# Will this change to a Trainium2 kernel pass its check?

The kernel runs 3 model parts in a row (bertl, olmo1, exaone) on the 8 cores of one Trainium2 chip. It is written with Tile and Bass and kept as a source tree under src/, which a build step joins into one file. The check builds it, runs it in the instruction-level simulator with the race detector on, and compares the outputs with a reference. The source before the change passes.

## The change

~~~diff
--- a/src/olmo1/attend.py
+++ b/src/olmo1/attend.py
@@ -85,7 +85,7 @@
         end(ends, soft.copied, bank[4])
         end(ends, soft.recip, t["o_sm"])
         end(ends, kept, bank[2])
-        end(ends, turned, t["o_rope"], t["o_cst"])
+        end(ends, turned, t["o_rope"], t["o_turn"], t["o_cst"])
         end(ends, scaled, t["o_mixT0"], t["o_r"], bank[6])
 def rest(k):
     t, made = k.t, k.pe[3]
@@ -111,7 +111,7 @@
             qkv.turn(k, 1, h, bank[3 + 2 * h], h, turned, (made.sem, 1 + h))
         end(ends, made, t["swap"])
         end(ends, raw, t["o_v"], bank[7])
-        end(ends, turned, t["o_rope"], t["o_cst"], t["o_qk0"], t["o_qk1"], bank[3], bank[5])
+        end(ends, turned, t["o_rope"], t["o_turn"], t["o_cst"], t["o_qk0"], t["o_qk1"], bank[3], bank[5])
 class Late:
     def __init__(self, k, i):
         self.k, self.i = k, i
--- a/src/olmo1/plan.py
+++ b/src/olmo1/plan.py
@@ -8,7 +8,7 @@
     rows += [("o_cst", 194 * KB, (P, 2, 512), BF, "o_enter", "o_qkv")]
     rows += [("o_n0", 96 * KB, (P, 512), BF, "b_close", "o_enter"), *((f"o_nt{i}", 97 * KB + 512 * i, (P, 256), BF, "b_close", "o_enter") for i in range(2))]
     rows += [(f"o_ng{i}", (175 + 4 * i) * KB, (P, 8, 256), BF, "o_enter", "o_qkv") for i in range(2)]
-    rows += [("o_rope", 77 * KB, (P, 4, 2, 256), BF, "o_qkv", "o_attend")]
+    rows += [("o_rope", 67 * KB, (P, 2, 2, 256), BF, "o_qkv", "o_out"), ("o_turn", 95 * KB, (P, 2, 2, 256), BF, "o_qkv", "o_out")]
     rows += [(f"o_qk{h}", (188 + 2 * h) * KB, (P, 2, 512), BF, "o_qkv", "o_attend") for h in range(2)]
     rows += [("o_v", 192 * KB, (P, 4, 256), BF, "o_qkv", "o_attend")]
     rows += [("o_p", 184 * KB, (P, 2, 2, 512), BF, "o_attend", "o_attend"), ("o_pT0", 163 * KB, (P, 2, 2, 512), BF, "o_attend", "o_attend"), ("o_pT1", 139 * KB, (P, 2, 2, 512), BF, "o_out", "o_out")]
--- a/src/olmo1/qkv.py
+++ b/src/olmo1/qkv.py
@@ -22,7 +22,7 @@
 def turn(k, g, h, bank, ring, count, swapped):
     nc, t = k.nc, k.t
     cos, sin = (t["o_cst"][:, i, 256 * g : 256 * g + 256].unsqueeze(1).to_broadcast([P, 2, 256]) for i in (0, 1))
-    a, b = t["o_rope"][:, 2, :, :], t["o_rope"][:, 3, :, :]
+    a, b = t["o_turn"][:, 0, :, :], t["o_turn"][:, 1, :, :]
     count.up(nc.vector.tensor_tensor(a, t["o_rope"][:, ring, :, :], cos, ALU.mult))
     nc.vector.wait_ge(*swapped)
     count.up(nc.vector.tensor_tensor(b, bank[:].rearrange("p (n c) -> p n c", n=2), sin, ALU.mult))
--- a/src/schedule.py
+++ b/src/schedule.py
@@ -106,8 +106,8 @@
         b_close.norm(k, "B")
         o_attend.second(k)
         late[2].score()
-        e_loads.past(k, "k", 2, 4, gate=(k.pe[0], 1))
-        o_loads.hidden(k, "u", range(8))
+        o_loads.hidden(k, "u", range(8), gate=(k.pe[0], 1))
+        e_loads.past(k, "k", 2, 4)
         o_loads.down(k, 2, 8)
         o_ffn.gates(k, 0, 1)
         late[2].turn()
@@ -121,22 +121,21 @@
         o_out.project(k, "B")
         scatter(m, 1, got["B"], out["B"])
     y0 = {n: k.nc.dram_tensor(f"y0{n}", [8, 128, g.width], BF) for n, g in GROUPS}
-    o_ffn.gates(k, 5, 7)
-    e_keys.run(k, 4, 8)
-    o_ffn.gates(k, 7, 8)
+    o_ffn.gates(k, 5, 8)
     e_attend.clear(k)
-    o_ffn.ups(k, 0, 3)
+    o_ffn.ups(k, 0, 1)
     o_out.add(k, "B")
     o_loads.down(k, 0, 2)
     e_loads.queries(k)
-    e_loads.past(k, "v", 0, 4)
-    with meeting(k, [t["o_hgB"]]) as m:
-        o_ffn.ups(k, 3, 4)
+    with meeting(k, [t["o_hgB"]], "b") as m:
+        o_ffn.ups(k, 1, 2)
         o_out.norm(k, "B")
-        o_ffn.ups(k, 4, 6)
+        o_ffn.ups(k, 2, 3)
         o_out.flip(k, "B")
         gather(m, 0, t["o_hgB"][:], t["o_htB"][:])
-        o_ffn.ups(k, 6, 8)
+    e_keys.run(k, 4, 8)
+    e_loads.past(k, "v", 0, 4)
+    o_ffn.ups(k, 3, 8)
     with meeting(k, list(y0.values()), "y0") as m:
         for i, n in enumerate("AB"):
             gather(m, i, y0[n][:, :, :], t[f"b_y0{n}"][:])
~~~

## Review

The change moves o_rope, adds o_turn, reorders loads and e_keys.run, and names a meeting "b". What order of phases does LIFE in src/schedule.py hold?

~~~text
$ cat -n src/schedule.py | sed -n '1,80p'
1	from src.bertl import attend as b_attend, close as b_close, ffn as b_ffn, flip as b_flip, loads as b_loads, out as b_out
2	from src.bertl import plan as b_plan
3	from src.bertl.config import A, B, GROUPS, pieces
4	from src.common import consts
5	from src.common.base import BF
6	from src.common.exchange import gather, gather_rows, meeting, scatter
7	from src.common.first import Stores
8	from src.common.warm import bridge
9	from src.exaone import attend as e_attend, ffn as e_ffn, keys as e_keys, loads as e_loads, out as e_out
10	from src.exaone import plan as e_plan, qkv as e_qkv
11	from src.olmo1 import attend as o_attend, close as o_close, enter as o_enter, ffn as o_ffn, fold as o_fold, loads as o_loads, out as o_out
12	from src.olmo1 import plan as o_plan, qkv as o_qkv, tables as o_tables
13	from src.olmo1.config import PARTS
14	LIFE = ["start", "b_flip", "b_qkv", "b_attend", "b_out", "b_up", "b_down", "b_close", "o_enter", "o_qkv", "o_attend", "o_out", "e_keys"]
15	LIFE += ["o_ffnA", "o_closeA", "e_qkv", "e_attend", "e_flip", "e_mix", "e_out", "e_norm", "e_ffn", "e_close", "o_upB", "o_downB", "o_closeB", "end"]
16	def place(k, arena):
17	    for table in (consts.table("start", "end"), b_plan.table(), o_plan.table(), e_plan.table()):
18	        arena.place(table, LIFE)
19	def run(k):
20	    bertl(k)
21	    olmo1(k)
22	    group_b(k)
23	def bertl(k):
24	    t = k.t
25	    b_loads.first(k)
26	    k.stores = Stores(k)
27	    consts.make(k.nc, t)
28	    b_loads.vectors(k)
29	    o_loads.first(k)
30	    e_loads.first(k)
31	    e_qkv.tables(k)
32	    b_loads.hidden(k, gate=(k.pe[2], 3))
33	    b_loads.own(k)
34	    o_loads.projections(k, "q")
35	    bridge(k, 7, 14)
36	    b_flip.run(k)
37	    out, got = ({n: [t[f"b_{x}{p}"] for p in pieces(n)] for n in "AB"} for x in "sg")
38	    with meeting(k, [*got["A"], *got["B"], *(t[f"b_xg{c}"] for c in ("A0", "A1", "B0"))], sems=5) as m:
39	        b_attend.run(k)
40	        b_out.project(k, "A")
41	        scatter(m, 0, got["A"], out["A"])
42	        b_out.project(k, "B")
43	        scatter(m, 1, got["B"], out["B"])
44	        o_tables.columns(k)
45	        b_out.spread(k, ("g_a", "b_a"))
46	        b_out.residual(k)
47	        e_loads.past(k, "k", 0, 1, gate=(k.pe[0], 1))
48	        bridge(k, 5, 8)
49	        b_out.add(k, "A")
50	        b_out.norm(k, "A", A)
51	        b_out.add(k, "B")
52	        b_out.flip(k, "A", A)
53	        for i in range(2):
54	            gather(m, 2 + i, t[f"b_xgA{i}"][:], t[f"b_x1tA{i}"][:])
55	        b_out.norm(k, "B", B)
56	        b_out.flip(k, "B", B)
57	        gather(m, 4, t["b_xgB0"][:], t["b_x1tB0"][:])
58	    b_out.spread(k, ("g_m", "b_m"))
59	    o_fold.run(k, "q")
60	    bridge(k, 3, 6)
61	    o_loads.projections(k, "kv", gate=(k.pe[1], 1))
62	    e_loads.past(k, "k", 1, 2)
63	    with meeting(k, [*got["A"], t["o_ng0"], t["o_ng1"]], sems=4) as m:
64	        b_ffn.up(k, "A", 0)
65	        b_ffn.up(k, "A", 1)
66	        for i in range(2):
67	            b_ffn.down(k, "A", 4 * i, 4 * i + 4)
68	            scatter(m, i, got["A"][2 * i : 2 * i + 2], out["A"][2 * i : 2 * i + 2])
69	        b_ffn.up(k, "B", 0)
70	        o_loads.output(k, gate=(k.pe[3], 1))
71	        b_close.add(k, "A")
72	        b_ffn.down(k, "B", 0, 1)
73	        b_close.norm(k, "A")
74	        b_ffn.down(k, "B", 1, 3)
75	        o_enter.norm(k)
76	        b_ffn.down(k, "B", 3, 4)
77	        o_enter.flip(k)
78	        for i in range(2):
79	            gather(m, 2 + i, t[f"o_ng{i}"][:], t[f"o_nt{i}"][:])
80	    o_fold.run(k, "k")
~~~

Lines 14-15 of src/schedule.py give LIFE, in which o_out stands after o_attend and before e_keys. Which rows of src/olmo1/plan.py share 67-69 KB and 95-97 KB with the new o_rope and o_turn?

~~~text
$ cat -n src/olmo1/plan.py | sed -n '1,60p'
1	from src.common.arena import KB
2	from src.common.base import BF, F32, P
3	def table():
4	    rows = [(f"o_raw{n}", at * KB, (P, 16, 256), BF, first, "o_qkv") for n, at, first in (("q", 155, "start"), ("k", 139, "b_up"), ("v", 147, "b_up"))]
5	    rows += [("o_fold", 163 * KB, (P, 4, 256), F32, "b_out", "b_down")]
6	    rows += [(f"o_cs{i}", (9 + i) * KB, (P, 4, P), BF, "start", "o_enter") for i in range(2)]
7	    rows += [("vec_a", 11 * KB, (P, 4, 4), BF, "start", "b_flip"), ("cols", 205 * KB + 512, (P, 16), F32, "b_flip", "b_down")]
8	    rows += [("o_cst", 194 * KB, (P, 2, 512), BF, "o_enter", "o_qkv")]
9	    rows += [("o_n0", 96 * KB, (P, 512), BF, "b_close", "o_enter"), *((f"o_nt{i}", 97 * KB + 512 * i, (P, 256), BF, "b_close", "o_enter") for i in range(2))]
10	    rows += [(f"o_ng{i}", (175 + 4 * i) * KB, (P, 8, 256), BF, "o_enter", "o_qkv") for i in range(2)]
11	    rows += [("o_rope", 77 * KB, (P, 4, 2, 256), BF, "o_qkv", "o_attend")]
12	    rows += [(f"o_qk{h}", (188 + 2 * h) * KB, (P, 2, 512), BF, "o_qkv", "o_attend") for h in range(2)]
13	    rows += [("o_v", 192 * KB, (P, 4, 256), BF, "o_qkv", "o_attend")]
14	    rows += [("o_p", 184 * KB, (P, 2, 2, 512), BF, "o_attend", "o_attend"), ("o_pT0", 163 * KB, (P, 2, 2, 512), BF, "o_attend", "o_attend"), ("o_pT1", 139 * KB, (P, 2, 2, 512), BF, "o_out", "o_out")]
15	    rows += [(f"o_mixT{i}", (198 + i) * KB, (P, 2, 256), BF, "o_attend", "o_out") for i in range(2)]
16	    rows += [("o_r", 201 * KB, (P, 2, 256), BF, "o_attend", "o_attend")]
17	    rows += [("o_sm", 205 * KB + 704, (P, 2, 4), F32, "o_attend", "o_attend"), ("o_inv", 205 * KB + 736, (P, 2, 2), BF, "o_attend", "o_attend")]
18	    rows += [("o_st0", 205 * KB + 768, (P, 12), F32, "b_close", "o_enter")]
19	    rows += [("o_wo", 131 * KB, (P, 2, 2048), BF, "b_out", "o_out")]
20	    for n, x, at in (("A", "s", (123, 127)), ("A", "g", (107, 111)), ("B", "s", (147, 151)), ("B", "g", (99, 103))):
21	        rows += [(f"o_{x}{n}{h}", at[h] * KB, (P, 2048), BF, "o_attend", "o_out") for h in range(2)]
22	    rows += [(f"o_wg{i}", (35 + 4 * i) * KB, (P, 2, 1024), BF, "o_qkv", "o_upB") for i in range(8)]
23	    rows += [(f"o_wu{i}", (67 + 4 * i) * KB, (P, 2, 1024), BF, "o_ffnA", "o_upB") for i in range(8)]
24	    rows += [(f"o_wd{j}", (99 + 4 * j) * KB, (P, 2048), BF, "o_ffnA", "o_downB") for j in range(8)]
25	    rows += [("o_gm", 183 * KB, (P, 512), BF, "o_attend", "o_out"), ("o_vec", 200 * KB, (4, 512), BF, "o_qkv", "o_out"), ("o_hid", 131 * KB, (P, 8, 256), BF, "o_ffnA", "o_downB")]
26	    rows += [("o_u", 196 * KB, (P, 512), F32, "o_out", "e_keys")]
27	    rows += [("o_sgA", 163 * KB, (P, 8, 256), BF, "o_ffnA", "o_ffnA")]
28	    rows += [("o_sg", 163 * KB, (P, 2, 256), BF, "o_closeA", "o_upB")]
29	    for i, n in enumerate("AB"):
30	        rows += [
31	            (f"o_yd{n}", (202 + i) * KB, (P, 512), BF, "o_enter", "o_out"),
32	            (f"o_x1{n}", (175 + 2 * i) * KB, (P, 512), F32, "o_out", "o_close" + n),
33	            (f"o_h2{n}", (179 + i) * KB, (P, 512), BF, "o_out", "o_ffnA"),
34	            (f"o_ht{n}", (181 + i) * KB, (P, 512), BF, "o_out", "o_ffnA"),
35	            (f"o_hg{n}", (184 if i else 167) * KB, (P, 8, 512), BF, "e_keys" if i else "o_out", "o_upB" if i else "o_ffnA"),
36	            (f"o_st{n}", 205 * KB + 832 + 64 * i, (P, 12), F32, "o_out", "o_out"),
37	        ]
38	    rows += [("o_y1A", 164 * KB, (P, 512), BF, "o_closeA", "end"), ("o_allA", 51 * KB, (P, 8, 512), BF, "o_downB", "end")]
39	    for i in range(3):
40	        rows += [(f"o_allB{i}", (59 + 8 * i) * KB, (P, 8, 512), BF, "o_downB", "end"), (f"o_y1B{i}", (83 + i) * KB, (P, 512), BF, "o_downB", "end")]
41	        for n, first, last in (("A", "o_ffnA", "o_closeA"), ("B", "o_downB", "o_closeB")):
42	            rows += [(f"o_d{x}{n}{h}{i}", (base + 4 * h + (0, 2, 3)[i]) * KB, (P, 512 if i else 1024), BF, first, last) for x, base in (("s", 135), ("g", 143)) for h in range(2)]
43	    return rows
~~~

Line 23 of src/olmo1/plan.py places o_wu0 at 67 KB and o_wu7 at 95 KB from o_ffnA, so the new o_rope and o_turn meet them; the old o_rope at 77 KB met o_wu2 and o_wu3. Hazards to settle: memory held by o_rope or o_turn, load queue order, the lost gate on past k, the named meeting, moved e_keys.run. Which engine and counters do the accesses to o_rope in src/olmo1/qkv.py use?

~~~text
$ cat -n src/olmo1/qkv.py | sed -n '1,60p'
1	from src.common.base import ACT, ALU, P
2	from src.olmo1.config import SCALE
3	TILES = [(4 * q + b, b * 64 + q * 32) for b in range(4) for q in range(2)]
4	def project(k, g, h, bank):
5	    for i, n in enumerate("qk"):
6	        for j, (kt, at) in enumerate(TILES):
7	            w, x = k.t[f"o_raw{n}"][:, kt, 128 * h : 128 * h + 128], k.t[f"o_ng{g}"][:, :, at : at + 32]
8	            ins = k.nc.tensor.matmul(bank[:, 256 * i : 256 * i + 256], w, x, start=not i and not j, stop=j == 7, skip_group_check=True)
9	    return ins
10	def values(k, g, v, bank):
11	    for j, (kt, at) in enumerate(TILES):
12	        for r in range(4):
13	            x = k.t[f"o_ng{g}"][:, 4 * v + r, at : at + 32]
14	            to = bank[32 * r : 32 * r + 32, v * 256 : v * 256 + 256]
15	            ins = k.nc.tensor.matmul(to, x, k.t["o_rawv"][:, kt, :], start=not v and not j, stop=j == 7, skip_group_check=True)
16	    return ins
17	def keep(k, bank, ring, count):
18	    for i, scale in enumerate((SCALE, 1.0)):
19	        count.up(k.nc.scalar.activation(k.t["o_rope"][:, ring, i, :], bank[:, 256 * i : 256 * i + 256], ACT.Copy, scale=scale))
20	def swap(k, bank, ring):
21	    return k.nc.tensor.matmul(bank[:], k.t["swap"][:], k.t["o_rope"][:, ring, :, :].rearrange("p n c -> p (n c)"), start=True, stop=True)
22	def turn(k, g, h, bank, ring, count, swapped):
23	    nc, t = k.nc, k.t
24	    cos, sin = (t["o_cst"][:, i, 256 * g : 256 * g + 256].unsqueeze(1).to_broadcast([P, 2, 256]) for i in (0, 1))
25	    a, b = t["o_rope"][:, 2, :, :], t["o_rope"][:, 3, :, :]
26	    count.up(nc.vector.tensor_tensor(a, t["o_rope"][:, ring, :, :], cos, ALU.mult))
27	    nc.vector.wait_ge(*swapped)
28	    count.up(nc.vector.tensor_tensor(b, bank[:].rearrange("p (n c) -> p n c", n=2), sin, ALU.mult))
29	    nc.vector.wait_ge(count.sem, count.n)
30	    return count.up(nc.vector.tensor_tensor(t[f"o_qk{h}"][:, :, 256 * g : 256 * g + 256], a, b, ALU.add))
~~~

The lines of src/olmo1/plan.py did not show how a tile is taken or released. Where are Arena, end and the placement of rows defined in the common files?

~~~text
$ grep -rnE '^(class|def|    def) ' src/common
src/common/first.py:1:class Stores:
src/common/first.py:2:    def __init__(self, k):
src/common/first.py:4:    def put(self, out, src):
src/common/warm.py:3:def fill(k, bank, n):
src/common/warm.py:9:def bridge(k, bank, n):
src/common/arena.py:4:class Arena:
src/common/arena.py:5:    def __init__(self, k, stack):
src/common/arena.py:10:    def place(self, table, life):
src/common/arena.py:19:def _product(shape):
src/common/shares.py:2:def by_core(x, n):
src/common/shares.py:4:def by_piece(x, n):
src/common/shares.py:6:def make(k, name, jobs, tensors, banks, by_act=False):
src/common/shares.py:22:def add(k, bank, tok, parts, width, pieces, begun, at=0):
src/common/stream.py:4:def slices(dst, src):
src/common/stream.py:13:class Stream:
src/common/stream.py:14:    def __init__(self, k):
src/common/stream.py:17:    def feed(self, name, loads, queue=None, gate=None):
src/common/stream.py:32:def by_four(w):
src/common/order.py:2:class Count:
src/common/order.py:3:    def __init__(self, tc, name):
src/common/order.py:5:    def up(self, ins, by=1):
src/common/order.py:9:class Kit:
src/common/order.py:10:    def __init__(self, tc, ins, outs):
src/common/order.py:17:    def section(self, name):
src/common/order.py:28:def end(ends, count, *tensors, at=None):
src/common/order.py:30:def after(engine, count):
src/common/rows.py:6:class Group:
src/common/rows.py:11:    def mean(self):
src/common/rows.py:13:def stats(k, z, g, tmp, bank, eps):
src/common/rows.py:32:def apply(k, out, z, mean, rstd, gain, bias, scratch):
src/common/rows.py:41:def flip(k, outs, src, banks, width, step=1):
src/common/consts.py:19:def table(first, last):
src/common/consts.py:21:def make(nc, t):
src/common/consts.py:22:    def fill(name, value):
src/common/consts.py:24:    def bands(name, steps, value):
src/common/consts.py:27:    def keep(name, pattern, op, value, base=0, mult=1):
src/common/vectors.py:3:def add(k, bank, rows, parts, width):
src/common/vectors.py:5:def spread(k, name, jobs, banks):
src/common/exchange.py:4:def meeting(k, recvs, stream=None, sems=None):
src/common/exchange.py:7:def scatter(cc, i, recvs, sends):
(53 lines in all)
~~~

Which rows of src/exaone/plan.py lie at 67-69 KB or 95-97 KB, and what memory do the moved e_keys and past tiles take?

~~~text
$ cat -n src/exaone/plan.py | sed -n '1,70p'
1	from src.common.arena import KB
2	from src.common.base import BF, F32, P
3	def table():
4	    rows = [("e_g", 2048, (P, 64), BF, "start", "b_flip"), ("e_cs", 2176, (P, 2, 32), BF, "start", "b_flip"), ("e_tab", 206 * KB + 512, (P, 2, 64), F32, "start", "e_qkv")]
5	    rows += [(f"e_kp{i}", (19 + 4 * i) * KB, (P, 4, 8, 64), BF, "b_up", "e_keys") for i in range(4)]
6	    rows += [(f"e_kT{i}", (3 + 4 * i) * KB, (P, 4, 512), BF, "e_keys", "e_attend") for i in range(4)]
7	    rows += [(f"e_vp{i}", (19 + 4 * i) * KB, (P, 4, 8, 64), BF, "o_ffnA", "e_mix") for i in range(4)]
8	    rows += [(f"e_w{n}", at * KB, (P, 16, m), BF, "o_ffnA", "e_qkv") for n, at, m in (("q", 151, 256), ("k", 159, 64), ("v", 161, 64))]
9	    rows += [(f"e_wo{i}", (192 + 4 * i) * KB, (P, 2048), BF, "o_ffnA", "e_out") for i in range(2)]
10	    rows += [("e_wg", 135 * KB, (P, 16, 512), BF, "e_qkv", "e_ffn"), *((f"e_wu{i}", (151 + 4 * i if i < 3 else 19) * KB, (P, 4, 512), BF, "e_attend" if i < 3 else "e_out", "e_ffn") for i in range(4))]
11	    rows += [(f"e_wd{i}", (3 + 4 * i) * KB, (P, 2048), BF, "e_flip", "e_close") for i in range(4)]
12	    rows += [("e_xr", 167 * KB, (P, 4, 512), BF, "o_closeA", "e_qkv"), ("e_parts0", 171 * KB, (P, 4, 512), BF, "o_closeA", "e_norm"), ("e_parts1", 167 * KB, (P, 4, 512), BF, "e_ffn", "e_close")]
13	    rows += [("e_x1", 175 * KB, (P, 512), F32, "e_qkv", "e_close"), ("e_y", 179 * KB, (P, 512), F32, "e_out", "e_close"), ("e_part", 181 * KB, (P, 512), BF, "e_out", "e_close")]
14	    rows += [(f"e_g{n}", (182 + i) * KB, (P, 512), BF, "o_closeA", "e_close") for i, n in enumerate("am")]
15	    rows += [("e_qb", 200 * KB, (P, 16, 32), BF, "o_ffnA", "e_attend"), ("e_xT", 201 * KB, (P, 17, 16), BF, "o_ffnA", "e_qkv")]
16	    rows += [("e_mT", 201 * KB + 544, (P, 2, 32), BF, "o_ffnA", "e_out"), ("e_hid", 201 * KB + 672, (P, 4, 32), BF, "o_ffnA", "e_close")]
17	    rows += [("e_kn", 201 * KB + 928, (P, 16), BF, "e_attend", "e_attend"), ("e_rs", 201 * KB + 960, (P, 2), F32, "e_qkv", "e_qkv")]
18	    rows += [("e_u", 202 * KB, (P, 2, 64), F32, "e_qkv", "e_qkv"), ("e_v", 202 * KB + 512, (P, 2, 64), F32, "e_qkv", "e_qkv"), ("e_qd", 203 * KB, (P, 2, 2, 64), BF, "e_qkv", "e_attend")]
19	    rows += [("e_vn", 203 * KB + 512, (16, 64), BF, "e_qkv", "e_mix"), ("e_sm", 203 * KB + 640, (P, 8), F32, "e_attend", "e_mix"), ("e_pnm", 203 * KB + 672, (P, 16), BF, "e_attend", "e_flip")]
20	    rows += [("e_pn", 203 * KB + 704, (16, P), BF, "e_flip", "e_mix"), *((f"e_p{i}", (204 - 39 * i) * KB, (P, 4, P), BF, "e_attend", "e_flip") for i in range(2))]
21	    rows += [("e_pT", 179 * KB, (P, 2, 4, P), BF, "e_flip", "e_mix"), ("e_m", 181 * KB, (P, 256), BF, "e_mix", "e_mix")]
22	    rows += [("e_xb", 165 * KB, (P, 512), BF, "e_out", "e_close"), ("e_x1h", 166 * KB, (P, 256), BF, "e_norm", "e_ffn")]
23	    rows += [("e_sg", 166 * KB + 512, (P, 4, 16), BF, "e_ffn", "e_ffn"), ("e_ss", 166 * KB + 640, (P, 2), F32, "e_out", "e_close")]
24	    return rows
~~~

Which rows of src/bertl/plan.py lie at 67-69 KB or 95-97 KB up to o_qkv or o_out?

~~~text
$ cat -n src/bertl/plan.py | sed -n '1,60p'
1	from src.bertl.config import GROUPS, SPREAD, pieces
2	from src.common.arena import KB
3	from src.common.base import BF, F32, P
4	def table():
5	    rows = [(f"b_x{i}", (99 + 2 * i) * KB, (P, 1024), BF, "start", "b_flip") for i in range(6)]
6	    rows += [(f"b_xt{b}", (111 + 6 * b) * KB, (P, 8, 384), BF, "b_flip", "b_attend") for b in range(2)]
7	    rows += [(f"b_w{n}", (123 + 2 * i) * KB, (P, 8, P), BF, "start", "b_attend") for i, n in enumerate("qkv")]
8	    for b in range(2):
9	        rows += [(f"b_{n}t{b}", 129 * KB + 768 * (2 * i + b), (P, 384), BF, "b_qkv", "b_attend") for i, n in enumerate("qk")]
10	        rows += [(f"b_v{b}", 132 * KB + 768 * b, (P, 3, P), BF, "b_qkv", "b_attend")]
11	        rows += [(f"b_r{b}", 145 * KB + 512 + 768 * b, (P, 384), BF, "b_attend", "b_attend")]
12	        rows += [(f"b_pT{b}", 136 * KB + 512 + 4608 * b, (P, 2, 3, 384), BF, "b_attend", "b_attend")]
13	    rows += [("b_p", 133 * KB + 512, (P, 2, 2, 384), BF, "b_attend", "b_attend"), ("b_sm", 192 * KB + 512, (P, 2, 4), F32, "b_attend", "b_attend"), ("b_inv", 192 * KB + 544, (P, 6, 2), BF, "b_attend", "b_attend")]
14	    rows += [("b_wo", 147 * KB, (P, 1024), BF, "start", "b_out")]
15	    for i, n in enumerate(SPREAD):
16	        rows += [(f"b_{n}A", (183 + i) * KB, (P, 512), BF, "b_attend", "b_close"), (f"b_{n}B", 15 * KB + 512 * i, (P, 256), BF, "b_attend", "o_out")]
17	    rows += [("b_vecA", 3 * KB, (2, 6, 512), BF, "start", "b_close"), ("b_vecB", 12 * KB, (4, 6, 256), BF, "start", "o_out")]
18	    rows += [("b_xo", 189 * KB, (96, 1024), BF, "start", "b_out")]
19	    rows += [(f"b_b{n}", 192 * KB + 32 * i, (P, 4 if n == "up" else 1), F32, "start", "b_down") for i, n in enumerate(("q", "k", "up"))]
20	    rows += [("b_bv", 192 * KB + 256, (P, P), BF, "start", "b_attend")]
21	    rows += [("b_mixT", 199 * KB + 512, (P, 6, P), BF, "b_attend", "b_out")]
22	    rows += [("b_wup", 35 * KB, (P, 8, 512), BF, "start", "b_down"), ("b_wdn", 43 * KB, (P, 4, 1024), BF, "start", "o_enter")]
23	    for n, g in GROUPS:
24	        a = n == "A"
25	        rows += [
26	            (f"b_z{n}", (195 if a else 17) * KB, (P, g.width), F32, "b_out", "b_close" if a else "o_out"),
27	            (f"b_hid{n}", (63 if a else 67) * KB, (P, 4, 8 * g.tok), BF, "b_up", "b_down" if a else "o_enter"),
28	            (f"b_x1{n}", 93 * KB + (0 if a else 1024), (P, g.width), BF, "b_out", "o_out"),
29	            (f"b_st{n}", 98 * KB + (0 if a else 64), (P, 12), F32, "b_out", "o_out"),
30	            (f"b_y0{n}", 204 * KB + (0 if a else 1024), (P, g.width), BF, "b_close", "o_out"),
31	        ]
32	    for i, n in enumerate(("A0", "A1", "B0")):
33	        rows += [(f"b_x1t{n}", 94 * KB + 512 * (i + 1), (P, 256), BF, "b_out", "b_up"), (f"b_xg{n}", (51 + 4 * i) * KB, (P, 8, 256), BF, "b_out", "b_down")]
34	    for i, n in enumerate((*pieces("A"), *pieces("B"))):
35	        rows += [(f"b_{x}{n}", (at + 2 * i) * KB, (P, 1024), BF, "b_attend", last) for x, at, last in (("s", 69, "o_enter"), ("g", 81, "o_out" if n in pieces("B") else "b_close"))]
36	    return rows
~~~

The rows show static bounds that do not overlap by their labels: b_hidB at 67 KB ends at o_enter, o_n0 at 96 KB ends at o_enter. What does the arena check when it places overlapping rows?

~~~text
$ cat -n src/common/arena.py | sed -n '1,40p'
1	from src.common.base import BF, F32, P
2	KB = 1024
3	SIZE = 207 * KB
4	class Arena:
5	    def __init__(self, k, stack):
6	        self.k, nc = k, k.nc
7	        stack.enter_context(nc.sbuf_tensor("arena", [P, SIZE // 4], F32))
8	        self.base, self.placed = nc.sbuf_base - SIZE, []
9	        k.bank = [nc.alloc_psum_tensor(f"bank{i}", [P, 512], F32) for i in range(8)]
10	    def place(self, table, life):
11	        for name, at, shape, dtype, first, last in table:
12	            size = (2 if dtype == BF else 4) * _product(shape[1:])
13	            a, b = life.index(first), life.index(last)
14	            assert at % 32 == 0 and at + size <= SIZE and a <= b, name
15	            for other, lo, hi, c, d in self.placed:
16	                assert at >= hi or at + size <= lo or a > d or b < c, f"{name} meets {other}"
17	            self.placed.append((name, at, at + size, a, b))
18	            self.k.t[name] = self.k.nc.alloc_sbuf_tensor_at(name, list(shape), dtype, offset=self.base + at)
19	def _product(shape):
20	    n = 1
21	    for s in shape:
22	        n *= s
23	    return n
~~~

The rows alone did not show how sections release tiles. What do Count, section, end and after do with the tiles given to them?

~~~text
$ cat -n src/common/order.py | sed -n '1,50p'
1	from contextlib import contextmanager
2	class Count:
3	    def __init__(self, tc, name):
4	        self.sem, self.n, self.past = tc.alloc_semaphore(name), 0, 0
5	    def up(self, ins, by=1):
6	        ins.then_inc(self.sem, by)
7	        self.n += by
8	        return self.n
9	class Kit:
10	    def __init__(self, tc, ins, outs):
11	        self.tc, self.nc, self.ins, self.outs = tc, tc.nc, ins, outs
12	        for name, n in (("pe", 4), ("ac", 4), ("ve", 5), ("po", 3)):
13	            setattr(self, name, [Count(tc, f"{name}{i}") for i in range(n)])
14	        self.counts = [*self.pe, *self.ac, *self.ve, *self.po]
15	        self.t = {}
16	    @contextmanager
17	    def section(self, name):
18	        for c in self.counts:
19	            c.past, c.n = c.past + c.n, 0
20	        ends, done = [], {}
21	        with self.tc.tile_critical(name=name, done=done):
22	            yield ends
23	            for c in self.counts:
24	                if c.n:
25	                    done[c.sem, c.n] = []
26	            for c, n, tensors in ends:
27	                done.setdefault((c.sem, n), []).extend(x[:] for x in tensors)
28	def end(ends, count, *tensors, at=None):
29	    ends.append((count, count.n if at is None else at, tensors))
30	def after(engine, count):
31	    engine.wait_ge(count.sem, count.n)
~~~

src/schedule.py feeds loads with and without a gate. What does the gate of a load do, and on which queue and semaphore does a load run?

~~~text
$ cat -n src/common/stream.py | sed -n '1,50p'
1	from src.common.base import BF
2	RING = 16
3	SLICE = 2048
4	def slices(dst, src):
5	    size = 2 if dst.dtype == BF else 4
6	    for n in dst.shape[1:]:
7	        size *= n
8	    n = min(max(1, size // SLICE), dst.shape[1])
9	    w = dst.shape[1] // n
10	    if w == 1 and len(dst.shape) > 2 and size > n * SLICE:
11	        return [x for i in range(n) for x in slices(dst[:, i], src[:, i])]
12	    return [(dst[:, i * w : i * w + w], src[:, i * w : i * w + w]) for i in range(n)]
13	class Stream:
14	    def __init__(self, k):
15	        self.k, self.i = k, 0
16	        self.sems = [k.tc.alloc_semaphore(f"load{i}") for i in range(RING)]
17	    def feed(self, name, loads, queue=None, gate=None):
18	        nc = self.k.nc
19	        queue = queue or nc.sync
20	        for i in range(0, len(loads), RING):
21	            done = {}
22	            with self.k.tc.tile_critical(name=f"{name}{i}", done=done):
23	                if gate and not i:
24	                    queue.wait_ge(gate[0].sem, gate[0].past + gate[0].n + gate[1])
25	                for tensor, parts in loads[i : i + RING]:
26	                    sem = self.sems[self.i % RING]
27	                    self.i += 1
28	                    parts = [x for dst, src in parts for x in slices(dst, src)]
29	                    for dst, src in parts:
30	                        queue.dma_start(out=dst, in_=src).then_inc(sem, 16)
31	                    done[sem, 16 * len(parts)] = [tensor[:]]
32	def by_four(w):
33	    return w[:, :].rearrange("(q p b) c -> p q (b c)", p=128, b=4)
~~~

The changed meeting for o_hgB now passes "b" as the third argument, which line 4 of src/common/exchange.py names stream. Where does that argument go?

~~~text
$ cat -n src/common/exchange.py | sed -n '1,50p'
1	from contextlib import contextmanager
2	from src.common.base import GROUP
3	@contextmanager
4	def meeting(k, recvs, stream=None, sems=None):
5	    with k.tc.collective(replica_groups=GROUP, shared_outs=[r[:] for r in recvs], sems=sems or len(recvs), stream=stream) as cc:
6	        yield cc
7	def scatter(cc, i, recvs, sends):
8	    n = 0
9	    for recv, send in zip(recvs, sends):
10	        n += cc.remote_dma_broadcast_einops(recv[:], send[:], remote_sem=cc.sems[i], rearrange="R (S i) f -> S (R i) f", sizes={"i": 16})
11	    cc.wait_inc(cc.sems[i], n, acquire=[recv[:] for recv in recvs])
12	def gather(cc, i, recv, send):
13	    to = "S p R f" if recv.shape[1] == 8 else "S R p f"
14	    n = cc.remote_dma_broadcast_einops(recv, send, remote_sem=cc.sems[i], repeat="R p f -> " + to)
15	    cc.wait_inc(cc.sems[i], n, acquire=[recv])
16	def gather_rows(cc, i, recv, send):
17	    n = 0
18	    for q in range(4):
19	        n += cc.remote_dma_broadcast_einops(recv[:, q, :], send[32 * q : 32 * q + 16, :], remote_sem=cc.sems[i], repeat="R i f -> S (R i) f")
20	    cc.wait_inc(cc.sems[i], n, acquire=[recv])
~~~

e_keys.run(k, 4, 8) moves behind the o_hgB gather in the change. Which tiles, banks, engines and counts does it use?

~~~text
$ cat -n src/exaone/keys.py | sed -n '1,60p'
1	from src.common.base import BF, P
2	from src.common.order import end
3	def run(k, lo, hi, by_act=False):
4	    nc, t = k.nc, k.t
5	    flipped, by_ve, by_ac, freed = k.pe[0], k.ve[0], k.ac[0], {}
6	    banks = [k.bank[i] for i in ((1, 2, 4, 0) if not lo else (4, 5, 7))]
7	    with k.section(f"e_keys{lo}") as ends:
8	        for u in range(lo, hi):
9	            bank = banks[u % len(banks)][:].bitcast(BF)
10	            if u >= lo + len(banks):
11	                nc.tensor.wait_ge(*freed[u - len(banks)])
12	            for i in range(8):
13	                src = t[f"e_kp{u // 2}"][:, 2 * (u % 2) + i // 4, 2 * (i % 4) : 2 * (i % 4) + 2, :].rearrange("p c e -> p (c e)")
14	                ins = nc.tensor.transpose(bank[:, i * P : (i + 1) * P], src, t["ident"][:])
15	            made = flipped.up(ins)
16	            out = t[f"e_kT{u // 2}"][:, 2 * (u % 2) : 2 * (u % 2) + 2, :].rearrange("p b s -> p (b s)")
17	            engine, copy, by = (nc.scalar, nc.scalar.copy, by_ac) if by_act or u % 2 else (nc.vector, nc.vector.tensor_copy, by_ve)
18	            engine.wait_ge(flipped.sem, made)
19	            freed[u] = by.sem, by.up(copy(out, bank))
20	            end(ends, by, t[f"e_kT{u // 2}"], banks[u % len(banks)])
21	            end(ends, flipped, t[f"e_kp{u // 2}"])
22	        end(ends, flipped, t["ident"])
~~~

The gates and ups of src/olmo1/ffn.py now stand in another order against e_keys.run. Which banks, counts and engines do they use?

~~~text
$ cat -n src/olmo1/ffn.py | sed -n '1,60p'
1	from src.common import shares
2	from src.common.base import ACT, ALU, P
3	from src.common.order import after, end
4	from src.common.shares import by_core, by_piece
5	from src.olmo1.config import PARTS
6	TILES = [(4 * q + b, b * P + q * 32) for b in range(4) for q in range(4)]
7	def project(k, name, n, j, bank):
8	    for i, (kt, at) in enumerate(TILES):
9	        w = k.t[f"o_w{n}{kt // 2}"][:, kt % 2, j * P : (j + 1) * P]
10	        ins = k.nc.tensor.matmul(bank[:, 0:256], w, k.t[f"o_hg{name}"][:, :, at : at + 32], start=i == 0, stop=i == 15)
11	    return ins
12	def gates(k, lo, hi):
13	    nc, t = k.nc, k.t
14	    made, acted = k.pe[0], k.ac[0]
15	    with k.section(f"o_gates{lo}") as ends:
16	        for j in range(lo, hi):
17	            if j >= lo + 4:
18	                nc.tensor.wait_ge(acted.sem, j - lo - 3)
19	            made.up(project(k, "A", "g", j, k.bank[j % 4]))
20	            nc.scalar.wait_ge(made.sem, j - lo + 1)
21	            acted.up(nc.scalar.activation(t["o_sgA"][:, j, :], k.bank[j % 4][:, 0:256], ACT.Silu))
22	        end(ends, made, *(t[f"o_wg{i}"] for i in range(8)), t["o_hgA"])
23	        end(ends, acted, t["o_sgA"], *(k.bank[j % 4] for j in range(lo, min(hi, lo + 4))))
24	def ups(k, lo, hi):
25	    nc, t = k.nc, k.t
26	    made, done = k.pe[0], k.ve[0]
27	    with k.section(f"o_ups{lo}") as ends:
28	        for j in range(lo, hi):
29	            if j >= lo + 4:
30	                nc.tensor.wait_ge(done.sem, j - lo - 3)
31	            made.up(project(k, "A", "u", j, k.bank[j % 4]))
32	            nc.vector.wait_ge(made.sem, j - lo + 1)
33	            done.up(nc.vector.tensor_tensor(by_piece(t["o_hid"][:, j, :], 2), by_core(k.bank[j % 4][:, 0:256], 2), by_core(t["o_sgA"][:, j, :], 2), ALU.mult))
34	        end(ends, made, t["o_hgA"], *(t[f"o_wu{i}"] for i in range(8)))
35	        end(ends, done, t["o_sgA"], t["o_hid"], *(k.bank[j % 4] for j in range(lo, min(hi, lo + 4))))
36	def gate_up(k, name, lo, hi):
37	    nc, t = k.nc, k.t
38	    made = {"g": k.pe[0], "u": k.pe[1]}
39	    acted, done = k.ac[0], k.ve[0]
40	    hid, sg = t["o_hid"], t["o_sg"]
41	    with k.section(f"o_up{name}{lo}") as ends:
42	        used = set()
43	        for u in range(lo, hi):
44	            j, n = u // 2, "gu"[u % 2]
45	            bank, free = k.bank[u % 4], (acted, done)[u % 2]
46	            if u - 4 >= lo:
47	                nc.tensor.wait_ge(free.sem, free.n - 1)
48	            made[n].up(project(k, name, n, j, bank))
49	            used.add((n, u % 4))
50	            if n == "g":
51	                after(nc.scalar, made["g"])
52	                if u - 3 >= lo:
53	                    nc.scalar.wait_ge(done.sem, done.n - 1)
54	                acted.up(nc.scalar.activation(sg[:, j % 2, :], bank[:, 0:256], ACT.Silu))
55	            else:
56	                after(nc.vector, made["u"])
57	                if u > lo:
58	                    after(nc.vector, acted)
59	                done.up(nc.vector.tensor_tensor(by_piece(hid[:, j, :], 2), by_core(bank[:, 0:256], 2), by_core(sg[:, j % 2, :], 2), ALU.mult))
60	        last = made["gu"[(hi - 1) % 2]]
~~~

How named streams get cc.sems and the scheduled place of the gated load stay open. Does the check show either of them, or do all outputs match?

## Verdict

1. Memory. The old o_rope lay at 77-81 KB; now o_rope takes 67-69 KB and o_turn 95-97 KB, until o_out. b_hidB ends at o_enter, b_x1tB0 at b_up, o_n0 at o_enter; o_wu0 and o_wu7 begin at o_ffnA. The assert in arena.py line 16 is met by these rows.
2. Release. qkv.py lines 26-30 use the sum tiles on vector, turned counts them, and each turn waits for swap. Both ends lists name o_turn, so closed.
3. Gate. The wait on pe[0] keeps its place and value, now before the o_wu loads. gates(0, 1) supplies the increment and reads o_wg and o_hgA, no o_wu, so a cycle is unlikely. The scheduler may move sections; this is weighed as open.
4. e_keys.run(4, 8) lists its banks in ends. e_vp loads alias e_kp and are still traced after it. pe[0] and ve[0] counts are per section.
5. Stream "b". The wait_inc of each meeting is traced inside it. How cc.sems are shared among streams was not read: open, likely harmless, as "y0" already runs so.
6. The heaviest risk is step 5; it likely comes out clean.

Forecast: passes.

## The check

~~~text
tile_stack_bertl_olmo1_exaone.py: 41 modules, 1795 lines
Relative error of output 0 in the simulator: 3.572e-03
Relative error of output 1 in the simulator: 6.363e-03
Relative error of output 2 in the simulator: 9.200e-03
1 passed
~~~

## What the pass rests on

The check passed, with relative errors of 3.572e-03, 6.363e-03 and 9.200e-03, and names neither open point of the trace. The order of e_keys.run(k, 4, 8) and the v loads onto the same bytes is one candidate. How do these lines stand in the changed src/schedule.py?

~~~text
$ cat -n src/schedule.py | sed -n '120,145p'
120	        o_ffn.gates(k, 4, 5)
121	        o_out.project(k, "B")
122	        scatter(m, 1, got["B"], out["B"])
123	    y0 = {n: k.nc.dram_tensor(f"y0{n}", [8, 128, g.width], BF) for n, g in GROUPS}
124	    o_ffn.gates(k, 5, 8)
125	    e_attend.clear(k)
126	    o_ffn.ups(k, 0, 1)
127	    o_out.add(k, "B")
128	    o_loads.down(k, 0, 2)
129	    e_loads.queries(k)
130	    with meeting(k, [t["o_hgB"]], "b") as m:
131	        o_ffn.ups(k, 1, 2)
132	        o_out.norm(k, "B")
133	        o_ffn.ups(k, 2, 3)
134	        o_out.flip(k, "B")
135	        gather(m, 0, t["o_hgB"][:], t["o_htB"][:])
136	    e_keys.run(k, 4, 8)
137	    e_loads.past(k, "v", 0, 4)
138	    o_ffn.ups(k, 3, 8)
139	    with meeting(k, list(y0.values()), "y0") as m:
140	        for i, n in enumerate("AB"):
141	            gather(m, i, y0[n][:, :, :], t[f"b_y0{n}"][:])
142	    store_y0(k, y0)
143	def shares_of(k, name):
144	    return ([[k.t[f"o_d{x}{name}{h}{i}"] for h in range(2)] for i in range(3)] for x in "sg")
145	def store_y0(k, y0):
~~~

The lines show e_keys.run(k, 4, 8) at line 136 directly before e_loads.past(k, "v", 0, 4) at line 137 of src/schedule.py. e_kp2, e_kp3 and e_vp2, e_vp3 share the bytes from 27 KB to 35 KB by src/exaone/plan.py lines 5 and 7. Does the traced order of these two lines alone keep the keys readable?

The change moves e_keys.run(k, 4, 8) and the v loads together, and the order of lines 136 and 137 likely keeps the keys alive. With the v loads traced first, the transposes at src/exaone/keys.py line 14 likely come after them and read v values through e_kp2. The check should report e_kp2 as overwritten by e_vp2.

~~~diff
--- a/src/schedule.py
+++ b/src/schedule.py
@@ -133,8 +133,8 @@
         o_ffn.ups(k, 2, 3)
         o_out.flip(k, "B")
         gather(m, 0, t["o_hgB"][:], t["o_htB"][:])
+    e_loads.past(k, "v", 0, 4)
     e_keys.run(k, 4, 8)
-    e_loads.past(k, "v", 0, 4)
     o_ffn.ups(k, 3, 8)
     with meeting(k, list(y0.values()), "y0") as m:
         for i, n in enumerate("AB"):
~~~

The kernel should build, and the simulator should stop at a transpose that reads e_kp2, with a message of the kind "potentially conflicting with" that names e_vp2. No deadlock and no race report should come.

~~~text
tile_stack_bertl_olmo1_exaone.py: 41 modules, 1795 lines
Relative error of output 0 in the simulator: 3.572e-03
Relative error of output 1 in the simulator: 6.363e-03
Relative error of output 2 in the simulator: 4.984e-01
E   AssertionError: relative error 4.984195e-01 > 2e-2 in output 2
E   assert 0.49841949029650034 < 0.02
1 failed
~~~

## Why

In the changed src/schedule.py, e_keys.run(k, 4, 8) still precedes the v loads, whose e_vp2 and e_vp3 share bytes with e_kp2 and e_kp3, and the check passed. With only these two lines swapped, output 2 failed at 4.984e-01 while outputs 0 and 1 kept their errors. The rows o_rope and o_turn end at o_out, before o_wu0 and o_wu7 begin at o_ffnA; the runs do not isolate these places, the moved gate or stream "b".

Expecting a "potentially conflicting with" message was wrong: the run reached the comparison, and only the values of output 2 were wrong.

In these runs, the kernel held with e_keys.run(k, 4, 8) traced before the v loads onto the same bytes, and gave wrong values with the v loads traced first.

Read before the verdict: src/schedule.py:1-80, src/olmo1/plan.py:1-60, src/olmo1/qkv.py:1-60, src/exaone/plan.py:1-70, src/bertl/plan.py:1-60, src/common/arena.py:1-40, src/common/order.py:1-50, src/common/stream.py:1-50, src/common/exchange.py:1-50, src/exaone/keys.py:1-60, src/olmo1/ffn.py:1-60.
